# Will this change to a Trainium2 kernel pass its check?

The kernel runs 4 model parts in a row (lintf, samvit, mingru, tinystar) on the 8 cores of one Trainium2 chip. It is written with Tile and Bass and kept as a source tree under src/, which a build step joins into one file. The check builds it, runs it in the instruction-level simulator with the race detector on, and compares the outputs with a reference. The source before the change passes.

## The change

~~~diff
--- a/src/common/elu.py
+++ b/src/common/elu.py
@@ -1,7 +1,7 @@
 from src.common.isa import ALU, FN
-def elu1(p, out, bank, low, grown, mark):
+def elu1(p, out, bank, low, grown, mark, free=None):
     v, half = bank.ap, bank.ap.shape[-1] // 2
-    m = p.act.after(mark).activation(low, v, FN.Relu, scale=-1.0)
+    m = p.act.after(mark, free).activation(low, v, FN.Relu, scale=-1.0)
     for h in (slice(0, half), slice(half, 2 * half)):
         g = p.act.after(m).activation(grown[:, h], low[:, h], FN.Exp, scale=-1.0)
         out_mark = p.dve.after(g).scalar_tensor_tensor(out[:, h], v[:, h], 0.0, grown[:, h], ALU.max, ALU.add)
--- a/src/lintf/attend.py
+++ b/src/lintf/attend.py
@@ -44,5 +44,6 @@
 def stage(p):
     spin(p, 6, 5, p.ident_ready)
     hT = norm(p)
-    return share(p, keys_values(p, hT))
+    kv = keys_values(p, hT)
+    return kv[0], share(p, kv)
 
--- a/src/lintf/mix.py
+++ b/src/lintf/mix.py
@@ -2,31 +2,30 @@
 from src.common.isa import ALU
 from src.common.mm import bias_col, bias_row, chain, cols_by, rows_by
 from src.common.turn import bf16, turn
-from src.common.warm import spin
 from src.lintf import config as C
 ALL = slice(0, 512)
 RESIDUAL = 7
-def queries(p):
+def queries(p, k):
     t, bank = p.t, p.bank[5]
     for j in range(4):
         s = slice(j * 128, j * 128 + 128)
         steps = cols_by(t("l.hT"), t("l.wq"), s) + [bias_col(p, t("l.rows"), C.ROW_Q, s, 128)]
-        m = chain(p, bank.ap[:, s], steps)
-    return elu1(p, t("l.qT").rearrange("p j r -> p (j r)"), bank, t("l.low"), t("l.exp"), m)
+        m = chain(p, bank.ap[:, s], steps, p.stream.mark("l.wq"))
+    return elu1(p, t("l.qT").rearrange("p j r -> p (j r)"), bank, t("l.low"), t("l.exp"), m, k)
 def residual(p):
     t = p.t
-    return chain(p, p.bank[RESIDUAL].ap, [(t("ident"), t("l.x")), bias_row(p, t("l.rows"), C.ROW_O, ALL, 128)], part="first")
-def summed(p):
+    return chain(p, p.bank[RESIDUAL].ap, [(t("ident"), t("l.x")), bias_row(p, t("l.rows"), C.ROW_O, ALL, 128)], p.bank[RESIDUAL].free, part="first")
+def summed(p, states):
     t, bank = p.t, p.bank[6]
     out = bank.ap[:, 0:260]
-    m = chain(p, out, [(t("ident"), t("l.states")[:, s, :]) for s in range(8)])
+    m = chain(p, out, [(t("ident"), t("l.states")[:, s, :]) for s in range(8)], [states.there, bank.free])
     return p.act.after(m).copy(t("l.state").rearrange("p j f -> p (j f)"), out)
 def ratio(p, q, state):
     t, pair = p.t, p.pairs[0]
     for par in range(2):
         lo, out = par * 64, pair[:, par, 0:260].rearrange("p (j f) -> p j f", j=4)
         for j in range(4):
-            lane = p.pe.after(q, state)
+            lane = p.pe.after(q, state, p.bank[par].free)
             m = (lane if j == 3 else lane.quiet).matmul(out[:, j, :], t("l.qT")[lo : lo + 64, j, :], t("l.state")[lo : lo + 64, j, :], start=True, stop=True)
     both = pair[:, :, 0:260].rearrange("p a (j f) -> p a j f", j=4)
     den = t("l.den")
@@ -41,11 +40,10 @@
     b = p.act.after(high).copy(t("l.mT")[:, 2:4, :], src(3))
     p.bank[2].free, p.bank[3].free = a, b
     return [a, b]
-def stage(p):
-    q = queries(p)
+def stage(p, k, states):
+    q = queries(p, k)
     residual(p)
-    spin(p, 4, 12)
-    state = summed(p)
+    state = summed(p, states)
     mT = ratio(p, q, state)
-    return chain(p, p.bank[RESIDUAL].ap, rows_by(p.t("l.mT"), p.t("l.wo"), ALL), mT, part="next")
+    return chain(p, p.bank[RESIDUAL].ap, rows_by(p.t("l.mT"), p.t("l.wo"), ALL), [mT, p.stream.mark("l.wo")], part="next")
 
--- a/src/lintf/mlp.py
+++ b/src/lintf/mlp.py
@@ -24,9 +24,9 @@
 def stage(p, x1):
     t, bank = p.t, p.bank[RESIDUAL]
     p.act.engine.preload_act_table(FN.Gelu_apprx_tanh)
-    spin(p, 4, 7)
+    spin(p, 4, 6)
     h2 = norm(p, x1)
-    hid = up_gelu(p, t("l.hid"), t("l.h2T"), t("l.up"), t("l.cols"), C.BIAS_UP, (0, 1, 2, 3), h2, [p.stream.mark("l.up1", "l.up2", "l.up3")] * 4)
+    hid = up_gelu(p, t("l.hid"), t("l.h2T"), t("l.up"), t("l.cols"), C.BIAS_UP, (0, 1, 2, 3), h2, [p.stream.mark("l.up0", "l.up1", "l.up2", "l.up3")] * 4)
     steps = [(t("l.hid")[:, j, :], t("l.down")[:, j, :], hid[j], p.stream.mark(f"l.down{j // 8}")) for j in range(16)]
     m = chain(p, bank.ap, [bias_row(p, t("l.rows"), C.ROW_DOWN, ALL, 128)] + steps, bank.free, part="next")
     return p.dve.after(m).tensor_copy(t("l.pair")[:, 1, :], bank.ap)
--- a/src/mingru/mlp.py
+++ b/src/mingru/mlp.py
@@ -11,11 +11,10 @@
     return p.bank[RESIDUAL].ap[: C.ROWS, :]
 def early(p):
     t = p.t
-    spin(p, 1, 6)
-    chain(p, residual(p), [(t("m.order"), t("m.y1")[:, 0:512]), bias_row(p, t("m.rows"), 0, ALL, C.ROWS)], part="first")
-def stage(p):
+    chain(p, residual(p), [(t("m.order"), t("m.y1")[:, 0:512]), bias_row(p, t("m.rows"), 0, ALL, C.ROWS)], p.bank[RESIDUAL].free, part="first")
+def stage(p, trail):
     t, rows = p.t, C.ROWS
-    x1 = chain(p, residual(p), rows_by(t("m.gT"), t("m.wo"), ALL), part="next")
+    x1 = chain(p, residual(p), rows_by(t("m.gT"), t("m.wo"), ALL), [trail.there, p.stream.mark("m.wo")], part="next")
     p.stream.through("t.wv", after=x1)
     spin(p, 1, 6)
     root = t("root")[:, 0:1]
@@ -28,7 +27,7 @@
         for b, w in ((gb, t("m.gate")), (ub, t("m.up"))):
             for n in range(4):
                 j = 4 * c + n
-                m = chain(p, p.bank[b].ap[:, n * rows : n * rows + rows], [(w[:, k, j * 128 : j * 128 + 128], t("m.h2T")[:, k, :]) for k in range(4)], h2)
+                m = chain(p, p.bank[b].ap[:, n * rows : n * rows + rows], [(w[:, k, j * 128 : j * 128 + 128], t("m.h2T")[:, k, :]) for k in range(4)], [h2, p.stream.mark("m.gate", "m.up"), p.bank[b].free])
             if b == gb:
                 view = lambda bank: bank.ap[:, 0 : 4 * rows].rearrange("p (n r) -> p n r", n=4)
                 g = p.act.after(m).activation(t("m.sg")[:, 4 * c : 4 * c + 4, :], view(p.bank[gb]), FN.Silu)
--- a/src/mingru/plan.py
+++ b/src/mingru/plan.py
@@ -23,13 +23,13 @@
         ("m.down", (128, 12, 512), BF16),
     ]),
     *pack("act", 0, (A, T), [("m.y1", (64, 768), BF16)]),
-    *pack("act", 2048, (A, G), [
+    *pack("act", 2048, (A, M), [
         ("m.total", (64, 2), F32),
         ("m.junk", (64, 512), BF16),
         ("m.xn", (64, 512), BF16),
         ("m.piece", (128, 4, 48), BF16),
     ]),
-    *pack("act", 5120, (G, G), [
+    *pack("act", 5120, (A, M), [
         ("m.th", (128, 320), F32),
         ("m.keep", (128, 320), F32),
         ("m.feed", (128, 320), F32),
@@ -37,7 +37,7 @@
         ("m.side", (128, 320), F32),
         ("m.g", (128, 8, 40), BF16),
     ]),
-    *pack("act", 2048, (M, T), [
+    *pack("act", 12288, (A, T), [
         ("m.xn2", (40, 512), BF16),
         ("m.h2T", (128, 4, 40), BF16),
         ("m.sg", (128, 12, 40), F32),
--- a/src/mingru/scan.py
+++ b/src/mingru/scan.py
@@ -7,12 +7,12 @@
     p.act.engine.preload_act_table(FN.Silu)
     m = consts.columns(p, t("m.vec"), t("m.cols")[:, 0:2], 7, None, p.act)
     p.pool.after(m).tensor_scalar(t("m.cols")[:, 2:3], t("m.cols")[:, 1:2], C.SHIFT, 0.5, ALU.add, ALU.mult)
-def stage(p):
+def stage(p, pieces):
     t, cols = p.t, p.t("m.cols")
     f, u, y = (p.bank[b].ap[:, 0 : C.LENGTH] for b in (4, 5, 6))
     x = t("m.pieces").rearrange("p r (k m j) -> p k m r j", k=4, j=4)
     over = lambda w: [(w[:, k, :], x[:, k, 0:10, :, :]) for k in range(4)]
-    mf, mu, my = chain(p, f, over(t("m.wf"))), chain(p, u, over(t("m.wu"))), chain(p, y, over(t("m.wy")))
+    mf, mu, my = chain(p, f, over(t("m.wf")), [pieces.there, p.stream.mark("m.wf", "m.wu", "m.wy"), [p.bank[b].free for b in (4, 5, 6)]]), chain(p, u, over(t("m.wu"))), chain(p, y, over(t("m.wy")))
     th, keep, feed, trail, side = (t("m." + n) for n in ("th", "keep", "feed", "trail", "side"))
     a = p.act.after(mf).activation(th, f, FN.Tanh, bias=cols[:, 2:3], scale=0.5)
     k = p.dve.after(a).tensor_scalar(keep, th, 0.5, 0.5, ALU.mult, ALU.add)
--- a/src/mingru/windows.py
+++ b/src/mingru/windows.py
@@ -8,12 +8,12 @@
     p.pool.tensor_tensor(t("m.fold"), ident[:, 0:64], ident[:, 64:128], ALU.add)
     p.pool.tensor_copy(t("m.order")[:, 0 : C.CRIT], ident[:N, C.REST : C.ROWS])
     p.pool.tensor_copy(t("m.order")[:, C.CRIT : C.ROWS], ident[:N, 0 : C.REST])
-def stage(p):
-    t, fold, halves = p.t, p.t("m.fold"), p.t("s.halves")
+def stage(p, halves):
+    t, fold, src = p.t, p.t("m.fold"), p.t("s.halves")
     low, twin, high = p.bank[0], p.bank[1], p.bank[2]
-    a = chain(p, low.ap[:N, :], [(fold, halves[:, 0:512])])
-    b = chain(p, twin.ap[:N, :], [(fold, halves[:, 0:512])])
-    c = chain(p, high.ap[:N, 0:256], [(fold, halves[:, 512:768])])
+    a = chain(p, low.ap[:N, :], [(fold, src[:, 0:512])], halves)
+    b = chain(p, twin.ap[:N, :], [(fold, src[:, 0:512])])
+    c = chain(p, high.ap[:N, 0:256], [(fold, src[:, 512:768])])
     y = p.dve.after(a).tensor_copy(t("m.y1")[:, 0:512], low.ap[:N, :])
     total, root = t("m.total")[:, 0:1], t("m.total")[:, 1:2]
     s = p.act.after(b).activation(t("m.junk"), twin.ap[:N, :], FN.Square, accum_out=total)
@@ -22,8 +22,8 @@
     xn = p.dve.after(y, s).scalar_tensor_tensor(t("m.xn"), t("m.y1")[:, 0:512], root, t("m.ga"), ALU.mult, ALU.mult)
     c = p.act.after(c).copy(t("m.y1")[:, 512:768], high.ap[:N, 0:256])
     (m,) = turn(p, t("m.xn"), (3,), ([0, 1, 2, 3],), xn)
-    src = bf16(p.bank[3])[:, 0 : 4 * N].rearrange("p (k r) -> p k r", k=4)
-    piece = p.dve.after(m).tensor_copy(t("m.piece"), src[:, :, 0 : C.SENT])
+    turned = bf16(p.bank[3])[:, 0 : 4 * N].rearrange("p (k r) -> p k r", k=4)
+    piece = p.dve.after(m).tensor_copy(t("m.piece"), turned[:, :, 0 : C.SENT])
     low.free, twin.free, high.free, p.bank[3].free = y, s, c, piece
-    return piece
+    return piece, c
 
--- a/src/samvit/attend.py
+++ b/src/samvit/attend.py
@@ -4,7 +4,6 @@
 from src.common.mm import bias_row, chain, cols_by, rows_by
 from src.common.norm import centred, statistics
 from src.common.turn import bf16, scaled, turn
-from src.common.warm import spin
 from src.samvit import config as C
 EVEN, ODD = 5, 6
 def prepare(p):
@@ -14,7 +13,6 @@
     p.dve.tensor_scalar(t("s.half")[:2, :], t("s.rows")[:2, :], 0.5, None, ALU.mult)
     for par, b in enumerate((EVEN, ODD)):
         chain(p, p.bank[b].ap[:, 0:384], [(t("flip"), t("s.hank")[:, par::2, :])], part="first")
-    spin(p, 4, 12)
 def norm(p, side):
     t, cols = p.t, p.t("s.cols")
     x = t("s.x").rearrange("p a f -> p (a f)")
--- a/src/samvit/mlp.py
+++ b/src/samvit/mlp.py
@@ -8,18 +8,18 @@
 RESIDUAL, PARTIAL = 1, 2
 def halves(p, pair):
     return [p.pairs[pair][:, 0, :], p.pairs[pair][:, 1, 0:256]]
-def early(p):
+def early(p, mT):
     t, x = p.t, p.t("s.x").rearrange("p a f -> p (a f)")
     for c, out in enumerate(halves(p, RESIDUAL)):
         cols = C.COLS[c]
         steps = [(t("ident"), x[:, C.CHUNKS[c]]), bias_row(p, t("s.rows"), C.ROW_O, cols, 128)]
-        steps += [(t("s.mT")[:, k, :], t("s.own")[:, k, cols]) for k in range(3)]
-        chain(p, out, steps, part="first")
-def projected(p):
+        steps += [(t("s.mT")[:, k, :], t("s.own")[:, k, cols], mT) for k in range(3)]
+        chain(p, out, steps, [p.bank[2].free, p.bank[3].free], part="first")
+def projected(p, heads):
     t = p.t
     other = t("s.other").rearrange("p (k r) -> p k r", k=3)
     for c, out in enumerate(halves(p, RESIDUAL)):
-        x1 = chain(p, out, [(other[:, k, :], t("s.far")[:, k, C.COLS[c]]) for k in range(3)], part="next")
+        x1 = chain(p, out, [(other[:, k, :], t("s.far")[:, k, C.COLS[c]]) for k in range(3)], [heads.there, p.stream.mark("s.far")], part="next")
     return x1
 def norm(p, x1):
     t, cols = p.t, p.t("s.cols")
@@ -37,19 +37,18 @@
         marks.append(m)
     xh = p.act.after(xn).activation(t("s.xh"), row, FN.Copy, scale=0.5)
     return marks, xh
-def stage(p):
+def stage(p, heads):
     t = p.t
     p.act.engine.preload_act_table(FN.Gelu_apprx_tanh)
-    spin(p, 4, 10)
-    x1 = projected(p)
+    x1 = projected(p, heads)
     p.stream.through("t.kn", after=x1)
-    spin(p, 4, 7)
+    spin(p, 4, 6)
     h2, xh = norm(p, x1)
-    hid = up_gelu(p, t("s.hid"), t("s.h2T"), t("s.up"), t("s.cols"), C.BIAS_UP, (0, 1, 6, 7), h2, [None] * 3)
+    hid = up_gelu(p, t("s.hid"), t("s.h2T"), t("s.up"), t("s.cols"), C.BIAS_UP, (0, 1, 6, 7), h2, [p.stream.mark("s.up0", "s.up1", "s.up2")] * 3)
     for c, out in enumerate(halves(p, PARTIAL)):
         steps = [bias_row(p, t("s.half"), C.ROW_DOWN, C.COLS[c], 128)]
         steps += [(t("s.hid")[:, j, :], t("s.down")[:, j, C.COLS[c]], hid[j], p.stream.mark(f"s.down{j // 6}")) for j in range(12)]
-        m = chain(p, out, steps)
+        m = chain(p, out, steps, p.bank[4 + c].free)
         m = p.dve.after(m, xh).tensor_tensor(t("s.part")[:, C.COLS[c]], out, t("s.xh")[:, C.COLS[c]], ALU.add)
     return m
 
--- a/src/samvit/plan.py
+++ b/src/samvit/plan.py
@@ -23,7 +23,7 @@
         ("s.xn", (128, 768), BF16),
         ("s.mT", (128, 3, 128), BF16),
     ]),
-    *pack("act", 4096, (A, A), [
+    *pack("act", 4096, (A, M), [
         ("s.hT", (128, 6, 128), BF16),
         ("s.qT", (128, 3, 128), BF16),
         ("s.kT", (128, 3, 128), BF16),
@@ -33,7 +33,7 @@
         ("s.pr", (128, 2, 3, 128), BF16),
         ("s.prT", (128, 2, 3, 128), BF16),
     ]),
-    *pack("act", 4096, (M, M), [
+    *pack("act", 11392, (A, M), [
         ("s.xh", (128, 768), F32),
         ("s.h2T", (128, 6, 128), BF16),
         ("s.hid", (128, 12, 128), BF16),
--- a/src/schedule.py
+++ b/src/schedule.py
@@ -36,60 +36,52 @@
         fill(p, nc.sync.partition_id())
         side = nc.vector.snap(nc.vector.partition_id() // 4)
         p.gathered = slots.gathered(p)
-        with p.section("l_attend"):
+        with p.section("lintf"):
             p.stream.through("l.up0")
             consts.make(p)
-            mine = l_attend.stage(p)
+            k, mine = l_attend.stage(p)
             states = exchange.gather(p, "states", t("l.states"), t("l.mine").rearrange("p j f -> p (j f)"), mine)
-            p.stream.through("l.down1", after=states.here)
-        with p.section("l_mlp"):
-            p.stream.through("s.own")
-            y = l_mlp.stage(p, l_mix.stage(p))
+            p.stream.through("s.own", after=states.here)
+            y = l_mlp.stage(p, l_mix.stage(p, k, states))
             rows = exchange.swap(p, "rows", t("l.pair")[:, 0, :], t("l.pair")[:, 1, :], y)
             p.stream.through("s.far", after=rows.here)
-        with p.section("s_attend"):
+        with p.section("samvit"):
             s_attend.prepare(p)
             qk, v = s_attend.stage(p, side)
             exchange.gather(p, "y0", p.gathered["y0"], t("l.pair")[:, 1, :], v)
+            m_windows.prepare(p)
             mT = s_scores.stage(p, qk, v)
             heads = exchange.swap(p, "heads", t("s.other"), t("s.mT").rearrange("p j r -> p (j r)"), mT)
             p.stream.through("s.down1", after=heads.here)
-        with p.section("s_mlp"):
-            m_windows.prepare(p)
-            s_mlp.early(p)
-            part = s_mlp.stage(p)
-            halves = exchange.scatter(p, "halves", t("s.halves"), t("s.part"), part, "R (m S j) c -> S (R m j) c", m=4, j=4)
-        with p.section("m_scan"):
+            s_mlp.early(p, mT)
+            part = s_mlp.stage(p, heads)
+            exchange.scatter(p, "halves", t("s.halves"), t("s.part"), part, "R (m S j) c -> S (R m j) c", m=4, j=4)
+        with p.section("mingru"):
             m_scan.prepare(p)
             t_keys.turn(p, range(0, 6), (4, 5), t_keys.double(p))
-            piece = m_windows.stage(p)
+            piece, y1 = m_windows.stage(p, None)
             pieces = exchange.gather(p, "pieces", t("m.pieces"), t("m.piece").rearrange("p k r -> p (k r)"), piece)
             p.stream.through("m.up", after=pieces.here)
-        with p.section("m_gates"):
             t_keys.turn(p, range(6, 12), (0, 1))
-            g = m_scan.stage(p)
-            exchange.scatter(p, "trail", t("m.gT"), t("m.g"), g)
-            exchange.gather(p, "y1", p.gathered["y1"], t("m.y1"), g)
+            g = m_scan.stage(p, pieces)
+            trail = exchange.scatter(p, "trail", t("m.gT"), t("m.g"), g)
+            exchange.gather(p, "y1", p.gathered["y1"], t("m.y1"), y1)
+            m_mlp.early(p)
+            m_mlp.stage(p, trail)
         outputs.by_rank(p, p.outs[0], p.gathered["y0"])
-        with p.section("m_mlp"):
-            m_mlp.early(p)
-            m_mlp.stage(p)
-        with p.section("t_attend"):
+        outputs.by_fours(p, p.outs[1], p.gathered["y1"], 0, 16, 0)
+        with p.section("tinystar"):
             p.stream.through("t.down")
             t_query.prepare(p)
             q, kv = t_query.stage(p)
             mT = t_attend.stage(p, q, *kv)
             t_mlp.early(p)
             h2 = t_mlp.project(p, mT)
-            exchange.gather(p, "h2s", t("t.h2s"), t("t.h2T").rearrange("p k r -> p (k r)"), h2)
+            h2s = exchange.gather(p, "h2s", t("t.h2s"), t("t.h2T").rearrange("p k r -> p (k r)"), h2)
             exchange.gather(p, "y2", p.gathered["y2"], t("m.y2"), h2)
-        outputs.by_fours(p, p.outs[1], p.gathered["y1"], 0, 16, 0)
+            shares = exchange.scatter(p, "shares", t("t.shares"), t("t.part"), t_mlp.stage(p, h2s), "R p (S c) -> S p R c")
+            exchange.gather(p, "all", t("t.all"), t("t.y"), t_total.stage(p, shares))
         outputs.by_fours(p, p.outs[2], p.gathered["y2"], 7, 3, 0)
         outputs.by_fours(p, p.outs[2], p.gathered["y2"], 0, 7, 3)
-        with p.section("t_mlp"):
-            part = t_mlp.stage(p)
-            exchange.scatter(p, "shares", t("t.shares"), t("t.part"), part, "R p (S c) -> S p R c")
-        with p.section("t_sum"):
-            exchange.gather(p, "all", t("t.all"), t("t.y"), t_total.stage(p))
-        nc.sync.dma_start(out=p.outs[3], in_=t("t.all").rearrange("p s c -> p (s c)"))
+        nc.scalar.dma_start(out=p.outs[3], in_=t("t.all").rearrange("p s c -> p (s c)"))
 
--- a/src/tinystar/mlp.py
+++ b/src/tinystar/mlp.py
@@ -25,13 +25,13 @@
     p.act.engine.preload_act_table(FN.Gelu_apprx_tanh)
     p.act.after(xn).copy(t("t.x1"), row)
     return h2
-def stage(p):
+def stage(p, h2s):
     t = p.t
     x = t("t.h2s").rearrange("p s (k m j) -> p k m s j", k=6, j=4)
-    hid = up_gelu(p, t("t.hid"), x, t("t.up"), t("t.cols"), C.BIAS_UP, (0, 1, 2), None, [None] * 3, per_bank=1)
+    hid = up_gelu(p, t("t.hid"), x, t("t.up"), t("t.cols"), C.BIAS_UP, (0, 1, 2), h2s.there, [p.stream.mark("t.up")] * 3, per_bank=1)
     marks = []
     for c, out in enumerate(banks(p, C.TOTAL)):
-        steps = [(t("t.sel"), t("t.x1")[:, C.COLS[c]]), bias_row(p, t("t.eighth"), C.ROW_DOWN, C.COLS[c], C.TOTAL)] + [(t("t.hid")[:, j, :], t("t.down")[:, j, C.COLS[c]], hid[j]) for j in range(3)]
+        steps = [(t("t.sel"), t("t.x1")[:, C.COLS[c]]), bias_row(p, t("t.eighth"), C.ROW_DOWN, C.COLS[c], C.TOTAL)] + [(t("t.hid")[:, j, :], t("t.down")[:, j, C.COLS[c]], hid[j], p.stream.mark("t.down")) for j in range(3)]
         m = chain(p, out, steps)
         marks.append(p.dve.after(m).tensor_copy(t("t.part")[:, C.COLS[c]], out) if c == 0 else p.act.after(m).copy(t("t.part")[:, C.COLS[c]], out))
     return marks
--- a/src/tinystar/plan.py
+++ b/src/tinystar/plan.py
@@ -26,7 +26,7 @@
         ("t.up", (128, 6, 384), BF16),
         ("t.down", (128, 3, 768), BF16),
     ]),
-    *pack("act", 11520, (A, S), [
+    *pack("act", 2048, (A, S), [
         ("t.xn", (12, 768), BF16),
         ("t.hT", (128, 6, 12), BF16),
         ("t.hf", (128, 6, 12), F32),
--- a/src/tinystar/total.py
+++ b/src/tinystar/total.py
@@ -1,6 +1,6 @@
 from src.common.isa import ALU, X
-def stage(p):
+def stage(p, shares):
     t = p.t
-    m = p.dve.tensor_reduce(t("t.sum"), t("t.shares").rearrange("p r c -> p c r"), X, ALU.add)
+    m = p.dve.after(shares.there).tensor_reduce(t("t.sum"), t("t.shares").rearrange("p r c -> p c r"), X, ALU.add)
     return p.dve.after(m).tensor_copy(t("t.y"), t("t.sum"))
 
~~~

## Review

The change merges sections, passes explicit marks to matrix chains, and moves activation offsets in three plan files. It restructures src/schedule.py most. In which order do sections and exchanges stand before the change, and what is declared ahead of them?

~~~text
$ cat -n src/schedule.py | sed -n '1,80p'
1	from contextlib import ExitStack
2	from src.common import consts, exchange, outputs, slots
3	from src.common.program import Program
4	from src.lintf import attend as l_attend
5	from src.lintf import loads as l_loads
6	from src.lintf import mix as l_mix
7	from src.lintf import mlp as l_mlp
8	from src.lintf import plan as l_plan
9	from src.mingru import loads as m_loads
10	from src.mingru import mlp as m_mlp
11	from src.mingru import plan as m_plan
12	from src.mingru import scan as m_scan
13	from src.mingru import windows as m_windows
14	from src.samvit import attend as s_attend
15	from src.samvit import loads as s_loads
16	from src.samvit import mlp as s_mlp
17	from src.samvit import plan as s_plan
18	from src.samvit import scores as s_scores
19	from src.tinystar import attend as t_attend
20	from src.tinystar import keys as t_keys
21	from src.tinystar import loads as t_loads
22	from src.tinystar import mlp as t_mlp
23	from src.tinystar import plan as t_plan
24	from src.tinystar import query as t_query
25	from src.tinystar import total as t_total
26	PLAN = [*consts.PLAN, *slots.PLAN, *l_plan.PLAN, *s_plan.PLAN, *m_plan.PLAN, *t_plan.PLAN]
27	def fill(p, core):
28	    m_own, m_late = m_loads.batches(p)
29	    t_own, t_first, t_late = t_loads.batches(p, core)
30	    for batches in (l_loads.batches(p), s_loads.batches(p, core), m_own, t_own, m_late, t_first, t_late):
31	        p.stream.add(batches)
32	def run(tc, ins, outs):
33	    with ExitStack() as stack, tc.manual_schedule():
34	        p = Program(tc, ins, outs, PLAN, stack)
35	        t, nc = p.t, p.nc
36	        fill(p, nc.sync.partition_id())
37	        side = nc.vector.snap(nc.vector.partition_id() // 4)
38	        p.gathered = slots.gathered(p)
39	        with p.section("l_attend"):
40	            p.stream.through("l.up0")
41	            consts.make(p)
42	            mine = l_attend.stage(p)
43	            states = exchange.gather(p, "states", t("l.states"), t("l.mine").rearrange("p j f -> p (j f)"), mine)
44	            p.stream.through("l.down1", after=states.here)
45	        with p.section("l_mlp"):
46	            p.stream.through("s.own")
47	            y = l_mlp.stage(p, l_mix.stage(p))
48	            rows = exchange.swap(p, "rows", t("l.pair")[:, 0, :], t("l.pair")[:, 1, :], y)
49	            p.stream.through("s.far", after=rows.here)
50	        with p.section("s_attend"):
51	            s_attend.prepare(p)
52	            qk, v = s_attend.stage(p, side)
53	            exchange.gather(p, "y0", p.gathered["y0"], t("l.pair")[:, 1, :], v)
54	            mT = s_scores.stage(p, qk, v)
55	            heads = exchange.swap(p, "heads", t("s.other"), t("s.mT").rearrange("p j r -> p (j r)"), mT)
56	            p.stream.through("s.down1", after=heads.here)
57	        with p.section("s_mlp"):
58	            m_windows.prepare(p)
59	            s_mlp.early(p)
60	            part = s_mlp.stage(p)
61	            halves = exchange.scatter(p, "halves", t("s.halves"), t("s.part"), part, "R (m S j) c -> S (R m j) c", m=4, j=4)
62	        with p.section("m_scan"):
63	            m_scan.prepare(p)
64	            t_keys.turn(p, range(0, 6), (4, 5), t_keys.double(p))
65	            piece = m_windows.stage(p)
66	            pieces = exchange.gather(p, "pieces", t("m.pieces"), t("m.piece").rearrange("p k r -> p (k r)"), piece)
67	            p.stream.through("m.up", after=pieces.here)
68	        with p.section("m_gates"):
69	            t_keys.turn(p, range(6, 12), (0, 1))
70	            g = m_scan.stage(p)
71	            exchange.scatter(p, "trail", t("m.gT"), t("m.g"), g)
72	            exchange.gather(p, "y1", p.gathered["y1"], t("m.y1"), g)
73	        outputs.by_rank(p, p.outs[0], p.gathered["y0"])
74	        with p.section("m_mlp"):
75	            m_mlp.early(p)
76	            m_mlp.stage(p)
77	        with p.section("t_attend"):
78	            p.stream.through("t.down")
79	            t_query.prepare(p)
80	            q, kv = t_query.stage(p)
~~~

schedule.py line 3 imports Program from src/common/program.py, and the change relies on its section, bank and mark objects. What does opening and closing a section do to waits and banks?

~~~text
$ cat -n src/common/program.py | sed -n '1,50p'
1	from contextlib import contextmanager
2	from src.common.arena import Arena
3	from src.common.lanes import EPOCH, Lane
4	from src.common.stream import Stream
5	class Bank:
6	    def __init__(self, ap):
7	        self.ap, self.free = ap, None
8	class Program:
9	    def __init__(self, tc, ins, outs, plan, stack):
10	        self.tc, self.nc = tc, tc.nc
11	        nc = tc.nc
12	        self.ins = {k: v[tuple(slice(None) for _ in v.shape)] for k, v in ins.items()}
13	        self.outs = [v[:, :] for v in outs]
14	        engines = dict(pe=nc.tensor, act=nc.scalar, dve=nc.vector, pool=nc.gpsimd)
15	        self.lanes = {k: Lane(k, e, tc.alloc_semaphore("lane_" + k)) for k, e in engines.items()}
16	        self.pe, self.act, self.dve, self.pool = (self.lanes[k] for k in engines)
17	        self.arena = Arena(tc, plan, stack)
18	        self.pairs = self.arena.pairs
19	        self.bank = [Bank(self.pairs[i // 2][:, i % 2, :]) for i in range(8)]
20	        self.stream = Stream(self)
21	        self.entered = False
22	    def t(self, name):
23	        return self.arena.ap(name)
24	    @contextmanager
25	    def section(self, name):
26	        done = {}
27	        EPOCH[0] += 1
28	        with self.tc.tile_critical(name=name, done=done):
29	            for lane in self.lanes.values():
30	                lane.begin()
31	            for bank in self.bank:
32	                bank.free = None
33	            self.stream.begin()
34	            self.finished, self.foreign = {}, []
35	            yield
36	            self.stream.finish(done)
37	            for sem, count, ap in self.foreign:
38	                done.setdefault((sem, count), []).append(whole(ap))
39	            for lane in self.lanes.values():
40	                assert lane.covered, f"{name}: the last instructions of {lane.name} raise nothing"
41	                if lane.count:
42	                    late = [whole(a) for n, a in lane.touched.items() if n not in self.finished]
43	                    done.setdefault((lane.sem, lane.count), []).extend(late)
44	            for tensor, mark in self.finished.values():
45	                done.setdefault((mark.sem, mark.count), []).append(tensor)
46	    def finish(self, ap, mark):
47	        self.finished[ap.tensor.name] = (whole(ap), mark)
48	def whole(ap):
49	    t = ap.tensor
50	    return t[tuple(slice(None) for _ in t.shape)]
~~~

In program.py lines 27 to 45 a section begins its lanes, resets bank.free to None and fills a done table from lanes and foreign semaphores. How do begin, after, mark and count work in lanes.py?

~~~text
$ cat -n src/common/lanes.py | sed -n '1,38p'
1	EPOCH = [0]
2	class Mark:
3	    def __init__(self, sem, count):
4	        self.sem, self.count, self.epoch = sem, count, EPOCH[0]
5	class Quiet:
6	    def __init__(self, lane):
7	        self.lane = lane
8	    def __getattr__(self, op):
9	        return lambda *args, **how: self.lane.issue(op, False, args, how)
10	class Lane:
11	    def __init__(self, name, engine, sem):
12	        self.name, self.engine, self.sem = name, engine, sem
13	        self.quiet = Quiet(self)
14	        self.begin()
15	    def begin(self):
16	        self.count, self.covered, self.seen, self.touched = 0, True, {}, {}
17	    def after(self, *marks):
18	        for m in marks:
19	            if isinstance(m, (list, tuple)):
20	                self.after(*m)
21	            elif m is not None and m.epoch == EPOCH[0] and self.seen.get(id(m.sem), 0) < m.count:
22	                self.engine.wait_ge(m.sem, m.count)
23	                self.seen[id(m.sem)] = m.count
24	        return self
25	    def issue(self, op, marked, args, how):
26	        for a in (*args, *how.values()):
27	            tensor = getattr(a, "tensor", None)
28	            if tensor is not None and tensor.name not in self.touched:
29	                self.touched[tensor.name] = a
30	        inst = getattr(self.engine, op)(*args, **how)
31	        self.covered = marked
32	        if not marked:
33	            return None
34	        inst.then_inc(self.sem, 1)
35	        self.count += 1
36	        return Mark(self.sem, self.count)
37	    def __getattr__(self, op):
38	        return lambda *args, **how: self.issue(op, True, args, how)
~~~

In schedule.py the gather and swap results states, pieces and heads are used for stream waits through a field named here. What does exchange.py return as here and there, and which semaphores does it increment?

~~~text
$ cat -n src/common/exchange.py | sed -n '1,32p'
1	from concourse.replica_groups import get_cc_xor_peer_info
2	from src.common.isa import GROUP
3	from src.common.lanes import Mark
4	CORES_PER_NODE = 128
5	class Sent:
6	    def __init__(self, here, there):
7	        self.here, self.there = here, there
8	def _semaphores(p, name):
9	    return [p.tc.alloc_semaphore(f"{name}_{end}", fresh=True) for end in ("in", "out")]
10	def _track(p, arrived, n, dst, sent, m, src):
11	    p.foreign += [(arrived, n, dst), (sent, m, src)]
12	    return Sent(Mark(sent, m), Mark(arrived, n))
13	def _broadcast(p, name, dst, src, ready, **how):
14	    arrived, sent = _semaphores(p, name)
15	    pool = p.pool.after(ready).engine
16	    if not p.entered:
17	        how["bir_kernel_barrier"], p.entered = GROUP, True
18	    trigger = pool.remote_dma_broadcast_einops(dst, src, remote_sem=arrived, local_sem=sent, **how)
19	    return _track(p, arrived, trigger.ins.remote_sem_inc(), dst, sent, pool.remote_dma_broadcast_local_sem_inc, src)
20	def gather(p, name, every, mine, ready):
21	    return _broadcast(p, name, every, mine, ready, repeat="R p f -> S p R f")
22	def scatter(p, name, out, mine, ready, pattern="R p S f -> S p R f", **sizes):
23	    return _broadcast(p, name, out, mine, ready, rearrange=pattern, sizes=sizes or None)
24	def swap(p, name, theirs, mine, ready):
25	    arrived, sent = _semaphores(p, name)
26	    pool = p.nc.gpsimd
27	    for arm in pool.switch_core_id(n=CORES_PER_NODE):
28	        peer = get_cc_xor_peer_info(arm.logical, 4)
29	        pool.wait_ge(ready.sem, ready.count)
30	        pool.remote_dma(theirs, mine, remote_sem=arrived, local_sem=sent, pid=peer.peer_pid, routing_id=peer.peer_routing_id, dma_engine_mask=peer.peer_dma_mask)
31	    n = bin(peer.peer_dma_mask).count("1")
32	    return _track(p, arrived, n, theirs, sent, n, mine)
~~~

The hazard is that banks lost their section wait. The y1 gather now waits on mark c from windows.stage, and stage gets None for halves. Which engine makes c, y and piece, and which banks does windows.py use?

~~~text
$ cat -n src/mingru/windows.py | sed -n '1,28p'
1	from src.common.isa import ALU, FN
2	from src.common.mm import chain
3	from src.common.turn import bf16, turn
4	from src.mingru import config as C
5	N = C.OWN
6	def prepare(p):
7	    t, ident = p.t, p.t("ident")
8	    p.pool.tensor_tensor(t("m.fold"), ident[:, 0:64], ident[:, 64:128], ALU.add)
9	    p.pool.tensor_copy(t("m.order")[:, 0 : C.CRIT], ident[:N, C.REST : C.ROWS])
10	    p.pool.tensor_copy(t("m.order")[:, C.CRIT : C.ROWS], ident[:N, 0 : C.REST])
11	def stage(p):
12	    t, fold, halves = p.t, p.t("m.fold"), p.t("s.halves")
13	    low, twin, high = p.bank[0], p.bank[1], p.bank[2]
14	    a = chain(p, low.ap[:N, :], [(fold, halves[:, 0:512])])
15	    b = chain(p, twin.ap[:N, :], [(fold, halves[:, 0:512])])
16	    c = chain(p, high.ap[:N, 0:256], [(fold, halves[:, 512:768])])
17	    y = p.dve.after(a).tensor_copy(t("m.y1")[:, 0:512], low.ap[:N, :])
18	    total, root = t("m.total")[:, 0:1], t("m.total")[:, 1:2]
19	    s = p.act.after(b).activation(t("m.junk"), twin.ap[:N, :], FN.Square, accum_out=total)
20	    s = p.dve.after(s).tensor_scalar(root, total, 1.0 / C.WIDTH, C.EPS, ALU.mult, ALU.add)
21	    s = p.pool.after(s).tensor_tensor(root, root, t("half")[:N, :], ALU.pow)
22	    xn = p.dve.after(y, s).scalar_tensor_tensor(t("m.xn"), t("m.y1")[:, 0:512], root, t("m.ga"), ALU.mult, ALU.mult)
23	    c = p.act.after(c).copy(t("m.y1")[:, 512:768], high.ap[:N, 0:256])
24	    (m,) = turn(p, t("m.xn"), (3,), ([0, 1, 2, 3],), xn)
25	    src = bf16(p.bank[3])[:, 0 : 4 * N].rearrange("p (k r) -> p k r", k=4)
26	    piece = p.dve.after(m).tensor_copy(t("m.piece"), src[:, :, 0 : C.SENT])
27	    low.free, twin.free, high.free, p.bank[3].free = y, s, c, piece
28	    return piece
~~~

windows.py makes y and piece on dve and c on act; piece follows y, and pool waits piece ahead of the y1 gather. More calls of chain now pass marks, and after skips a mark that is None (lanes.py line 21). How does chain in mm.py apply the marks and the part argument?

~~~text
$ cat -n src/common/mm.py | sed -n '1,16p'
1	def chain(p, out, steps, ready=None, part=None):
2	    for i, (a, b, *marks) in enumerate(steps):
3	        last = i == len(steps) - 1
4	        lane = p.pe.after(ready, marks)
5	        m = (lane if last else lane.quiet).matmul(out, a, b, start=part != "next" and i == 0, stop=last, skip_group_check=part is not None)
6	    return m
7	def rows_by(xT, w, cols):
8	    return [(xT[:, k, :], w[:, k, cols]) for k in range(xT.shape[1])]
9	def cols_by(xT, w, cols):
10	    return [(w[:, k, cols], xT[:, k, :]) for k in range(xT.shape[1])]
11	def bias_row(p, stack, i, cols, rows):
12	    n = i + 1
13	    return (p.t("ident")[:n, i : i + 1].to_broadcast([n, rows]), stack[:n, cols])
14	def bias_col(p, stack, i, cols, rows):
15	    n = i + 1
16	    return (stack[:n, cols], p.t("ident")[:n, i : i + 1].to_broadcast([n, rows]))
~~~

The mingru section now joins windows, key turns, scan and mlp. scan.stage takes pieces and waits on the free marks of banks 4, 5 and 6. Which engine makes g, and what does scan.py leave in the bank.free fields?

~~~text
$ cat -n src/mingru/scan.py | sed -n '1,27p'
1	from src.common import consts
2	from src.common.isa import ALU, FN
3	from src.common.mm import chain
4	from src.mingru import config as C
5	def prepare(p):
6	    t = p.t
7	    p.act.engine.preload_act_table(FN.Silu)
8	    m = consts.columns(p, t("m.vec"), t("m.cols")[:, 0:2], 7, None, p.act)
9	    p.pool.after(m).tensor_scalar(t("m.cols")[:, 2:3], t("m.cols")[:, 1:2], C.SHIFT, 0.5, ALU.add, ALU.mult)
10	def stage(p):
11	    t, cols = p.t, p.t("m.cols")
12	    f, u, y = (p.bank[b].ap[:, 0 : C.LENGTH] for b in (4, 5, 6))
13	    x = t("m.pieces").rearrange("p r (k m j) -> p k m r j", k=4, j=4)
14	    over = lambda w: [(w[:, k, :], x[:, k, 0:10, :, :]) for k in range(4)]
15	    mf, mu, my = chain(p, f, over(t("m.wf"))), chain(p, u, over(t("m.wu"))), chain(p, y, over(t("m.wy")))
16	    th, keep, feed, trail, side = (t("m." + n) for n in ("th", "keep", "feed", "trail", "side"))
17	    a = p.act.after(mf).activation(th, f, FN.Tanh, bias=cols[:, 2:3], scale=0.5)
18	    k = p.dve.after(a).tensor_scalar(keep, th, 0.5, 0.5, ALU.mult, ALU.add)
19	    b = p.pool.after(a).tensor_scalar(feed, th, -0.5, 0.5, ALU.mult, ALU.add)
20	    d = p.dve.after(mu, b).scalar_tensor_tensor(feed, u, cols[:, 0:1], feed, ALU.add, ALU.mult)
21	    s = p.act.after(my).activation(side, y, FN.Silu)
22	    d = p.dve.after(k, d).tensor_tensor_scan(trail, keep, feed, 0.0, ALU.mult, ALU.add)
23	    split = lambda x, first, n: x[:, first : first + 8 * n].rearrange("p (m s j) -> p s m j", s=8, j=4)
24	    for c, (dst, first, n) in enumerate(((slice(0, C.CRIT), 8 * C.REST, C.CRIT), (slice(C.CRIT, C.ROWS), 0, C.REST))):
25	        out = t("m.g")[:, :, dst].rearrange("p s (m j) -> p s m j", j=4)
26	        m = p.dve.after(d, s).tensor_tensor(out, split(trail, first, n), split(side, first, n), ALU.mult)
27	    return m
~~~

mingru/mlp.py now follows scan.py in one section and waits on bank free marks and stream marks. Which banks does it write?

~~~text
$ cat -n src/mingru/mlp.py | sed -n '1,38p'
1	from src.common.isa import ALU, FN
2	from src.common.mm import bias_row, chain, rows_by
3	from src.common.norm import mean_square
4	from src.common.turn import bf16, turn
5	from src.common.warm import spin
6	from src.mingru import config as C
7	ALL = slice(0, 512)
8	RESIDUAL = 7
9	RING = ((1, 2), (3, 4), (5, 6))
10	def residual(p):
11	    return p.bank[RESIDUAL].ap[: C.ROWS, :]
12	def early(p):
13	    t = p.t
14	    spin(p, 1, 6)
15	    chain(p, residual(p), [(t("m.order"), t("m.y1")[:, 0:512]), bias_row(p, t("m.rows"), 0, ALL, C.ROWS)], part="first")
16	def stage(p):
17	    t, rows = p.t, C.ROWS
18	    x1 = chain(p, residual(p), rows_by(t("m.gT"), t("m.wo"), ALL), part="next")
19	    p.stream.through("t.wv", after=x1)
20	    spin(p, 1, 6)
21	    root = t("root")[:, 0:1]
22	    m = mean_square(p, residual(p), t("m.xn2"), t("root")[:, 1:2], root, C.EPS, x1)
23	    xn = p.dve.after(m).scalar_tensor_tensor(t("m.xn2"), residual(p), root[:rows, :], t("m.gm"), ALU.mult, ALU.mult)
24	    (m,) = turn(p, t("m.xn2"), (0,), ([0, 1, 2, 3],), xn)
25	    h2 = p.dve.after(m).tensor_copy(t("m.h2T"), bf16(p.bank[0])[:, 0 : 4 * rows].rearrange("p (k r) -> p k r", k=4))
26	    hid = []
27	    for c, (gb, ub) in enumerate(RING):
28	        for b, w in ((gb, t("m.gate")), (ub, t("m.up"))):
29	            for n in range(4):
30	                j = 4 * c + n
31	                m = chain(p, p.bank[b].ap[:, n * rows : n * rows + rows], [(w[:, k, j * 128 : j * 128 + 128], t("m.h2T")[:, k, :]) for k in range(4)], h2)
32	            if b == gb:
33	                view = lambda bank: bank.ap[:, 0 : 4 * rows].rearrange("p (n r) -> p n r", n=4)
34	                g = p.act.after(m).activation(t("m.sg")[:, 4 * c : 4 * c + 4, :], view(p.bank[gb]), FN.Silu)
35	        hid.append(p.dve.after(m, g).tensor_tensor(t("m.hid")[:, 4 * c : 4 * c + 4, :], view(p.bank[ub]), t("m.sg")[:, 4 * c : 4 * c + 4, :], ALU.mult))
36	    steps = [(t("m.hid")[:, j, :], t("m.down")[:, j, :], hid[j // 4], p.stream.mark("m.down")) for j in range(12)]
37	    m = chain(p, residual(p), steps, xn, part="next")
38	    return p.dve.after(m).tensor_copy(t("m.y2"), residual(p))
~~~

In mingru/mlp.py h2 is a dve mark later than g, which waited the bank 6 reader s. tinystar's stage chain reads t.x1 with no mark. What orders the act copy into t.x1, and which banks does the stage take?

~~~text
$ cat -n src/tinystar/mlp.py | sed -n '1,37p'
1	from src.common.gelu import up_gelu
2	from src.common.isa import FN
3	from src.common.mm import bias_row, chain, rows_by
4	from src.common.norm import centred, statistics
5	from src.tinystar import config as C
6	from src.tinystar.query import affine, turned
7	B = C.SEQS
8	PAIR = 2
9	def banks(p, rows):
10	    return [p.pairs[PAIR][:rows, 0, :], p.pairs[PAIR][:rows, 1, 0:256]]
11	def early(p):
12	    t = p.t
13	    for c, out in enumerate(banks(p, B)):
14	        steps = [(t("ident")[:B, :B], t("m.y2")[:B, C.CHUNKS[c]]), bias_row(p, t("t.rows"), C.ROW_O, C.COLS[c], B)]
15	        chain(p, out, steps, [p.bank[4].free, p.bank[5].free], part="first")
16	def project(p, mT):
17	    t = p.t
18	    for c, out in enumerate(banks(p, B)):
19	        x1 = chain(p, out, rows_by(t("t.mT"), t("t.wo"), C.COLS[c]), [mT, p.stream.mark("t.wo")], part="next")
20	    row = p.pairs[PAIR][:B, :, :].rearrange("p a f -> p (a f)")[:, 0:768]
21	    root = statistics(p, row, C.COLS, t("stat"), t("mean"), t("root")[:, 0:1], C.EPS, x1)
22	    xn = centred(p, t("t.xn"), row, t("mean"), t("root")[:, 0:1], root)
23	    m, src = turned(p, t("t.xn"), range(6), 1, xn)
24	    h2 = affine(p, t("t.h2T"), src, C.GAIN_M, C.BIAS_M, m)
25	    p.act.engine.preload_act_table(FN.Gelu_apprx_tanh)
26	    p.act.after(xn).copy(t("t.x1"), row)
27	    return h2
28	def stage(p):
29	    t = p.t
30	    x = t("t.h2s").rearrange("p s (k m j) -> p k m s j", k=6, j=4)
31	    hid = up_gelu(p, t("t.hid"), x, t("t.up"), t("t.cols"), C.BIAS_UP, (0, 1, 2), None, [None] * 3, per_bank=1)
32	    marks = []
33	    for c, out in enumerate(banks(p, C.TOTAL)):
34	        steps = [(t("t.sel"), t("t.x1")[:, C.COLS[c]]), bias_row(p, t("t.eighth"), C.ROW_DOWN, C.COLS[c], C.TOTAL)] + [(t("t.hid")[:, j, :], t("t.down")[:, j, C.COLS[c]], hid[j]) for j in range(3)]
35	        m = chain(p, out, steps)
36	        marks.append(p.dve.after(m).tensor_copy(t("t.part")[:, C.COLS[c]], out) if c == 0 else p.act.after(m).copy(t("t.part")[:, C.COLS[c]], out))
37	    return marks
~~~

tinystar/mlp.py line 26 drops the mark of the act copy that reads pair 2 and writes t.x1; lines 34 and 35 then overwrite pair 2 and read t.x1 on pe, with hid[j] only from the third step. Does up_gelu make pe wait on act or on a bank before that?

~~~text
$ cat -n src/common/gelu.py | sed -n '1,17p'
1	from src.common.isa import FN
2	PER_BANK = 4
3	def up_gelu(p, hid, xT, w, cols, bias, ring, ready, landed, per_bank=PER_BANK):
4	    tiles, rows, deep = hid.shape[1], hid.shape[2], xT.shape[1]
5	    marks = []
6	    for g in range(0, tiles, per_bank):
7	        bank = p.bank[ring[(g // per_bank) % len(ring)]]
8	        mine = range(g, min(g + per_bank, tiles))
9	        for j in mine:
10	            for k in range(deep):
11	                lane = p.pe.after(ready, landed[g // per_bank], bank.free)
12	                last = j == mine[-1] and k == deep - 1
13	                m = (lane if last else lane.quiet).matmul(bank.ap[:, (j - g) * rows : (j - g + 1) * rows], w[:, k, j * 128 : j * 128 + 128], xT[:, k, :], start=k == 0, stop=k == deep - 1)
14	        for j in mine:
15	            marks.append(p.act.after(m).activation(hid[:, j, :], bank.ap[:, (j - g) * rows : (j - g + 1) * rows], FN.Gelu_apprx_tanh, bias=cols[:, bias + j : bias + j + 1]))
16	        bank.free = marks[-1]
17	    return marks
~~~

up_gelu makes pe wait on ready, landed and bank.free; its act marks go into the returned list and, one per group, into bank.free (line 16). None of these is the mark of the t.x1 copy, so tinystar/mlp.py lines 26 and 35 look unordered at pair 2 and t.x1. Which banks and lanes do turned and affine use in tinystar/query.py?

~~~text
$ cat -n src/tinystar/query.py | sed -n '1,61p'
1	from src.common import consts
2	from src.common.isa import ALU, FN
3	from src.common.mm import bias_col, bias_row, chain, cols_by, rows_by
4	from src.common.norm import centred, statistics
5	from src.common.turn import bf16
6	from src.tinystar import config as C
7	B = C.SEQS
8	TILES = (0, 1, 2, 3, 0, 1)
9	def prepare(p):
10	    t, pool = p.t, p.pool
11	    p.cols_t = consts.columns(p, t("t.vec"), t("t.cols"), 7, None, p.act)
12	    pool.tensor_copy(t("t.swap")[:, 0:64], t("ident")[:, 64:128])
13	    pool.tensor_copy(t("t.swap")[:, 64:128], t("ident")[:, 0:64])
14	    pool.tensor_copy(t("t.sel"), t("t.pick"))
15	    p.dve.tensor_scalar(t("t.eighth"), t("t.rows")[0:2, :], 0.125, None, ALU.mult)
16	    p.act.engine.preload_act_table(FN.Exp)
17	    p.zeros = [pool.memset(t("t.qq"), 0.0), pool.memset(t("t.pr")[:, :, 1, 320:384], 0.0)]
18	def affine(p, out, src, gain, bias, mark):
19	    cols, shape = p.t("t.cols"), [128, 6, B]
20	    m = p.dve.after(mark).tensor_tensor(p.t("t.hf"), src, cols[:, gain : gain + 6].rearrange("p (k a) -> p k a", a=1).to_broadcast(shape), ALU.mult)
21	    return p.dve.after(m).tensor_tensor(out, p.t("t.hf"), cols[:, bias : bias + 6].rearrange("p (k a) -> p k a", a=1).to_broadcast(shape), ALU.add)
22	def turned(p, xn, tiles, bank, mark):
23	    dst = bf16(p.bank[bank])[:, 0 : 6 * B]
24	    for n, k in enumerate(tiles):
25	        lane = p.pe.after(mark, p.bank[bank].free)
26	        m = (lane if n == 5 else lane.quiet).transpose(dst[:, n * B : n * B + B], xn[:, k * 128 : k * 128 + 128], p.t("ident")[:B, :B])
27	    return m, dst.rearrange("p (k r) -> p k r", k=6)
28	def stage(p):
29	    t, cols = p.t, p.t("t.cols")
30	    x = t("m.y2")[:B, :]
31	    root = statistics(p, x, C.CHUNKS, t("stat"), t("mean"), t("root")[:, 0:1], C.EPS, None)
32	    xn = centred(p, t("t.xn")[:, 0:512], x, t("mean"), t("root")[:, 0:1], root)
33	    m, src = turned(p, t("t.xn"), TILES, 0, xn)
34	    hT = affine(p, t("t.hT"), src, C.GAIN_A, C.BIAS_A, [m, p.cols_t])
35	    p.bank[0].free = hT
36	    q, qb = None, p.bank[1]
37	    for j in range(6):
38	        q = chain(p, qb.ap[:, j * B : j * B + B], cols_by(t("t.hT"), t("t.wq"), slice(j * 128, j * 128 + 128)), hT)
39	    out = qb.ap[:, 0 : 6 * B].rearrange("p (k r) -> p k r", k=6)
40	    bias = cols[:, C.BIAS_Q : C.BIAS_Q + 6].rearrange("p (k a) -> p k a", a=1).to_broadcast([128, 6, B])
41	    q = p.dve.after(q).tensor_tensor(t("t.hf"), out, bias, ALU.add)
42	    q = p.dve.after(q).tensor_scalar(t("t.qT"), t("t.hf"), C.SCALE, None, ALU.mult)
43	    s = chain(p, p.bank[0].ap[:, 0 : 6 * B], [(t("t.swap"), t("t.qT").rearrange("p k r -> p (k r)"))], [q, p.bank[0].free])
44	    swapped = p.bank[0].ap[:, 0 : 6 * B].rearrange("p (k r) -> p k r", k=6)
45	    marks = []
46	    for lo, even, odd in ((0, t("t.qT"), swapped), (64, swapped, t("t.qT"))):
47	        for first, src in ((0, even), (6, odd)):
48	            dst, part = t("t.qq")[lo : lo + 64, :, first : first + 6], src[lo : lo + 64, :, :].rearrange("p k r -> p r k")
49	            marks.append(p.act.after(s, p.zeros).copy(dst, part) if src is swapped else p.dve.after(s, p.zeros).tensor_copy(dst, part))
50	    p.bank[0].free = marks
51	    return marks, new_entries(p, hT)
52	def new_entries(p, hT):
53	    t, rows = p.t, p.t("t.rows")
54	    kb, vb = p.bank[2], p.bank[3]
55	    wk = t("t.wk").rearrange("p k a e -> p k (a e)")
56	    k = chain(p, kb.ap[:, 0:B], cols_by(t("t.hT"), wk, slice(0, 128)) + [bias_col(p, rows, C.ROW_K, slice(0, 128), B)], hT)
57	    v = chain(p, vb.ap[:B, 0:64], rows_by(t("t.hT"), t("t.wv"), slice(0, 64)) + [bias_row(p, rows, C.ROW_V, slice(0, 64), B)])
58	    k = p.act.after(k).copy(t("t.kT")[64:128, :, 2, 64], kb.ap[64:128, 0:B])
59	    v = p.act.after(v).copy(t("t.vnew"), vb.ap[:B, 0:64])
60	    kb.free = vb.free = v
61	    return k, p.stream.move(t("t.vn")[64:65, :, 5, :], t("t.vnew"), v)
~~~

query.py lines 18 to 27 show affine on dve and turned on pe, so h2 follows nothing of the act copy into t.x1. The tinystar section now joins attend.py, project and stage. Which banks does tinystar/attend.py touch, and does anything there put an act mark later than the t.x1 copy into bank.free?

~~~text
$ cat -n src/tinystar/attend.py | sed -n '1,65p'
1	from src.common.isa import ALU, FN, X, XY
2	from src.common.turn import bf16
3	from src.tinystar import config as C
4	SIZES = (384, 321)
5	MIX = 2
6	def scores(p, g, q, k):
7	    t, pair = p.t, p.pairs[1 + g]
8	    for s in range(C.PER_GROUP):
9	        b, out = C.PER_GROUP * g + s, slice(C.PAD * s, C.PAD * s + C.PAD)
10	        for half in range(2):
11	            lo = 64 * half
12	            lane = p.pe.after(q, k, p.bank[2 + 2 * g].free, p.bank[3 + 2 * g].free)
13	            last = s == 3 and half == 1
14	            m = (lane if last else lane.quiet).matmul(pair[out, half, 0:384], t("t.qq")[lo : lo + 64, b, :], t("t.kT")[lo : lo + 64, b, :, :].rearrange("p i n -> p (i n)"), start=True, stop=True)
15	    return m
16	def highest(p, g, m):
17	    return p.dve.after(m).tensor_reduce(p.t("t.top")[:, g : g + 1], p.pairs[1 + g][:, :, 0:384], XY, ALU.max, negate=True)
18	def raised(p, g, top):
19	    t, pair = p.t, p.pairs[1 + g]
20	    for half, n in enumerate(SIZES):
21	        m = p.act.after(top, p.zeros).activation(t("t.pr")[:, g, half, 0:n], pair[:, half, 0:n], FN.Exp, bias=t("t.top")[:, g : g + 1], accum_out=t("t.tot")[:, g, half : half + 1])
22	    p.bank[2 + 2 * g].free = p.bank[3 + 2 * g].free = m
23	    return m
24	def weights(p, g, m):
25	    t, bank = p.t, p.bank[g % 2]
26	    dst = bf16(bank)[:, 0:768].rearrange("p (j r) -> p j r", j=6)
27	    for j in range(6):
28	        lane = p.pe.after(m, bank.free)
29	        a = (j // 2) * 128
30	        k = (lane if j == 5 else lane.quiet).transpose(dst[:, j, :], t("t.pr")[:, g, j % 2, a : a + 128], t("ident"))
31	    bank.free = p.dve.after(k).tensor_copy(t("t.prT")[:, g, :, :], dst)
32	    return bank.free
33	def values(p, g, m, v):
34	    t, out = p.t, p.bank[MIX].ap[:, 64 * g : 64 * g + 64]
35	    for j in range(6):
36	        n = 128 if j < 5 else 65
37	        for s in range(C.PER_GROUP):
38	            b, rows = C.PER_GROUP * g + s, slice(C.PAD * s, C.PAD * s + C.PAD)
39	            lane = p.pe.after(m, v if j == 5 else None, p.bank[MIX].free)
40	            last = j == 5 and s == 3
41	            r = (lane if last else lane.quiet).matmul(out[rows, :], t("t.prT")[:n, g, j, rows], t("t.vn")[:n, b, j, :], start=j == 0, stop=j == 5)
42	    return r
43	def collected(p, m, inv):
44	    t, bank = p.t, p.bank[0]
45	    src = p.bank[MIX].ap[:, 0:192].rearrange("p (g e) -> p g e", g=3)
46	    d = p.dve.after(m, inv).tensor_tensor(t("t.mix"), src, t("t.inv").rearrange("p (g a) -> p g a", a=1).to_broadcast([128, 3, 64]), ALU.mult)
47	    p.bank[MIX].free = d
48	    dst = bf16(bank)[0:64, 0:384]
49	    for g in range(C.GROUPS):
50	        lane = p.pe.after(d, bank.free)
51	        k = (lane if g == 2 else lane.quiet).transpose(dst[:, 128 * g : 128 * g + 128], t("t.mix")[:, g, :], t("ident"))
52	    by_seq = dst.rearrange("p (b r) -> p b r", r=C.PAD)
53	    for par in range(2):
54	        d = p.dve.after(k).tensor_copy(t("t.mT")[64 * par : 64 * par + 64, :, :].rearrange("p j b -> p b j"), by_seq[:, :, 6 * par : 6 * par + 6])
55	    bank.free = d
56	    return d
57	def stage(p, q, k, v):
58	    groups = range(C.GROUPS)
59	    raw = [scores(p, g, q, k) for g in groups]
60	    tops = [highest(p, g, raw[g]) for g in groups]
61	    marks = [raised(p, g, tops[g]) for g in groups]
62	    for g in groups:
63	        m = values(p, g, weights(p, g, marks[g]), v)
64	    d = p.dve.after(marks[-1]).tensor_reduce(p.t("t.inv"), p.t("t.tot"), X, ALU.add)
65	    return collected(p, m, p.dve.after(d).reciprocal(p.t("t.inv"), p.t("t.inv")))
~~~

tinystar/attend.py leaves act marks in the free fields of banks that precede the t.x1 copy. No lines read after the copy give pe a mark for it before the first step. The open point is whether the check reports this pair.

## Verdict

1. The change merges ten sections into four and replaces boundary waits with marks; Sent.there and stream.mark now guard received tiles and loads.
2. y1 gather waits c (act); y (dve) precedes piece (dve), which pool waited for the pieces gather. This point is closed.
3. mingru/mlp.py reuses banks 4, 5, 6, whose free fields scan.py does not renew; h2 is a dve mark after g, and g waited d and s. This point is closed.
4. tinystar/mlp.py line 26: the act copy reads pair 2 and writes t.x1, and its mark is dropped. Formerly the boundary between t_attend and t_mlp ordered it.
5. Now stage line 35 runs chain(p, out, steps) without a mark: the first matmul reads t.x1 and overwrites pair 2. Before it, pe waited h2s.there and old bank.free marks (gelu.py line 11); h2 is dve (query.py lines 20, 21), independent of the copy. hid[0] is waited only at the third step.
6. Nothing orders the first matmul with the copy, so this weighs most and comes out as a data race.

Forecast: data race.

## The check

~~~text
tile_stack_lintf_samvit_mingru_tinystar.py: 43 modules, 1381 lines
E   concourse.bass_interp.WorkerRaceCondition: Worker process crashed during simulation: 1 (exit code 1), 2 (exit code 1), 3 (exit code 1), 4 (exit code 1), 5 (exit code 1), 7 (exit code 1), 8 (exit code 1)
E   Worker 1 raised bass_rust.RaceCondition: Single-core race (core 0)
E   READ(timed_kernel/t.x1_2444) without proper synchronization with prior op WRITE(timed_kernel/t.x1_2444) which is Activation instruction #96, but this READ is only synchronized with Activation instructions through #95.
E   Prior Instruction I-2445 : ACT TensorCopy wait:S[lane_dve]>=110 out=[dt.bfloat16@timed_kernel/t.x1_2444_set:[[768, 12], [1, 768]]] in=[dt.float32@pair2_set:[[1024, 12], [1, 768]]]  update:S[lane_act]++1 layer=timed_kernel
E   Current Instruction I-2479 :  PE Matmult out=[dt.float32@pair2_set:[[1024, 96], [1, 512]]] in=[dt.bfloat16@timed_kernel/t.x1_2444_set:[[768, 12], [1, 512]], dt.bfloat16@timed_kernel/t.sel_2126_set:[[96, 12], [1, 96]]] start_tensor_calc=True stop_tensor_calc=False tile_size=(32, 128) tile_position=(0, 0)  layer=timed_kernel
E   Prior WRITE AP: PhysicalAccessPattern(ap=[[768, 12], [1, 768]], offset=0, dtype=dt.bfloat16, dynamic_ap_info=None, memref='timed_kernel/t.x1_2444', memsetref='timed_kernel/t.x1_2444_set', shape_register=None, bass_ap=None)
E   Current READ AP: PhysicalAccessPattern(ap=[[768, 12], [1, 512]], offset=0, dtype=dt.bfloat16, dynamic_ap_info=None, memref='timed_kernel/t.x1_2444', memsetref='timed_kernel/t.x1_2444_set', shape_register=None, bass_ap=None)
E   Shadow view of prior WRITE:1473
E   Shadow view of current READ:1504
E   Prior Instruction Traceback:
E     File "test_sim_stack_lintf_samvit_mingru_tinystar.py", line 1161, in test_tile_stack_lintf_samvit_mingru_tinystar
E       _rtest()
E     File "test_sim_stack_lintf_samvit_mingru_tinystar.py", line 867, in test_tile_stack_lintf_samvit_mingru_tinystar
E       _ret = tile_stack_lintf_samvit_mingru_tinystar_kernel(tc, ins, outs)
E     File "src/main.py:16, in tile_stack_lintf_samvit_mingru_tinystar_kernel
E       schedule__run(tc, ins, outs)
E     File "src/schedule.py:79, in schedule__run
E       h2 = tinystar_mlp__project(p, mT)
E     File "src/tinystar/mlp.py:26, in tinystar_mlp__project
E       p.act.after(xn).copy(t("t.x1"), row)
E     File "src/common/lanes.py:38, in <lambda>
E       return lambda *args, **how: self.issue(op, True, args, how)
E     File "src/common/lanes.py:30, in issue
E       inst = getattr(self.engine, op)(*args, **how)
E   Current Instruction Traceback:
E     File "test_sim_stack_lintf_samvit_mingru_tinystar.py", line 1161, in test_tile_stack_lintf_samvit_mingru_tinystar
E       _rtest()
E     File "test_sim_stack_lintf_samvit_mingru_tinystar.py", line 867, in test_tile_stack_lintf_samvit_mingru_tinystar
E       _ret = tile_stack_lintf_samvit_mingru_tinystar_kernel(tc, ins, outs)
E     File "src/main.py:16, in tile_stack_lintf_samvit_mingru_tinystar_kernel
E       schedule__run(tc, ins, outs)
E     File "src/schedule.py:82, in schedule__run
E       shares = common_exchange__scatter(p, "shares", t("t.shares"), t("t.part"), tinystar_mlp__stage(p, h2s), "R p (S c) -> S p R c")
E     File "src/tinystar/mlp.py:35, in tinystar_mlp__stage
E       m = common_mm__chain(p, out, steps)
E     File "src/common/mm.py:5, in common_mm__chain
E       m = (lane if last else lane.quiet).matmul(out, a, b, start=part != "next" and i == 0, stop=last, skip_group_check=part is not None)
E     File "src/common/lanes.py:9, in <lambda>
E       return lambda *args, **how: self.lane.issue(op, False, args, how)
E     File "src/common/lanes.py:30, in issue
E       inst = getattr(self.engine, op)(*args, **how)
E   caused by RuntimeError: in instruction I-2479: OpDebugInfo(OpDebugInfoData { op_name: None, tensorizer_id: None, filename: Some("tile_stack_lintf_samvit_mingru_tinystar.py"), lineno: Some(94), bass_funcname: Some("common_lanes__Lane.issue"), kernel_name: Some("test_tile_stack_lintf_samvit_mingru_tinystar:timed_kernel"), 
E   (The other workers' errors are in this exception's `raised`, and on stderr.)
1 failed
~~~

## Finding the cause

The check reported a race: I-2479, a pe matmul at tinystar/mlp.py line 35, reads t.x1, written by the act copy of line 26, while pe had synchronised only through act instruction #95. The open question is whether a mark from that copy, carried by the free fields of banks 4 and 5, lets the kernel pass.

The message names t.x1: the act TensorCopy I-2445 (Activation instruction #96, src/tinystar/mlp.py line 26) writes it, and the pe Matmult I-2479 (line 35, through mm.py line 5) reads it, synchronised with act only through #95. Line 26 drops the mark of the copy. up_gelu makes pe wait for h2s.there and older bank.free marks; the gelu marks hid[j] come only from the third step of the down chain, after the first step has read t.x1 and overwritten pair 2, which the copy also reads. Before the change the copy stood in section t_attend and the matmul in section t_mlp. The change to src/schedule.py joined them in section tinystar, and t_mlp.stage received h2s but no mark for the copy.

~~~diff
--- a/src/tinystar/mlp.py
+++ b/src/tinystar/mlp.py
@@ -23,7 +23,7 @@
     m, src = turned(p, t("t.xn"), range(6), 1, xn)
     h2 = affine(p, t("t.h2T"), src, C.GAIN_M, C.BIAS_M, m)
     p.act.engine.preload_act_table(FN.Gelu_apprx_tanh)
-    p.act.after(xn).copy(t("t.x1"), row)
+    p.bank[4].free = p.bank[5].free = p.act.after(xn).copy(t("t.x1"), row)
     return h2
 def stage(p, h2s):
     t = p.t
@@ -32,7 +32,7 @@
     marks = []
     for c, out in enumerate(banks(p, C.TOTAL)):
         steps = [(t("t.sel"), t("t.x1")[:, C.COLS[c]]), bias_row(p, t("t.eighth"), C.ROW_DOWN, C.COLS[c], C.TOTAL)] + [(t("t.hid")[:, j, :], t("t.down")[:, j, C.COLS[c]], hid[j], p.stream.mark("t.down")) for j in range(3)]
-        m = chain(p, out, steps)
+        m = chain(p, out, steps, p.bank[4 + c].free)
         marks.append(p.dve.after(m).tensor_copy(t("t.part")[:, C.COLS[c]], out) if c == 0 else p.act.after(m).copy(t("t.part")[:, C.COLS[c]], out))
     return marks
 
~~~

The first matmul of the down chain will wait on pe for the act copy, which orders both the read of t.x1 and the overwrite of pair 2. The race on t.x1 should be gone and the kernel likely passes; another race later remains possible.

~~~text
tile_stack_lintf_samvit_mingru_tinystar.py: 43 modules, 1381 lines
Relative error of output 0 in the simulator: 2.728e-03
Relative error of output 1 in the simulator: 4.133e-03
Relative error of output 2 in the simulator: 5.144e-03
Relative error of output 3 in the simulator: 6.153e-03
1 passed
~~~

The fix was run again with one part left out at a time (lines of the changed kernel):
- src/tinystar/mlp.py:26: needed; without it: E   concourse.bass_interp.WorkerRaceCondition: Worker process crashed during simulation: 1 (exit code 1), 2 (exit code 1), 3 (exit code 1), 4 (exit code 1), 5 (exit code 1), 6 (exit code 1), 7 (exit c
- src/tinystar/mlp.py:35: needed; without it: E   concourse.bass_interp.WorkerRaceCondition: Worker process crashed during simulation: 1 (exit code 1), 2 (exit code 1), 3 (exit code 1), 4 (exit code 1), 5 (exit code 1), 6 (exit code 1), 7 (exit c

## Why

In src/schedule.py the change put t_attend, t_mlp and t_sum into one section, tinystar. In src/tinystar/mlp.py the act copy of line 26 writes t.x1 and reads pair 2, and its mark was dropped. The first matmul of the down chain (line 35) reads t.x1 and overwrites pair 2 on pe; hid[j] is waited on only from the third step. The check raised RaceCondition on t.x1: pe was synchronised with act only through #95; the copy is #96. With the mark kept in the free fields of banks 4 and 5 and passed to the chain, the kernel passed; leaving out either line brought WorkerRaceCondition back (tile not printed). The runs do not isolate the pair 2 overwrite. Here the t.x1 read held with a section boundary or a wait on the copy's mark between, and failed with neither.

Read before the verdict: src/schedule.py:1-80, src/common/program.py:1-50, src/common/lanes.py:1-38, src/common/exchange.py:1-32, src/mingru/windows.py:1-28, src/common/mm.py:1-16, src/mingru/scan.py:1-27, src/mingru/mlp.py:1-38, src/tinystar/mlp.py:1-37, src/common/gelu.py:1-17, src/tinystar/query.py:1-61, src/tinystar/attend.py:1-65.
